# Will this change to a Trainium2 kernel pass its check?

The kernel runs 3 model parts in a row (gemma, jetmoe, whisper) on the 8 cores of one Trainium2 chip. It is written with Tile and Bass and kept as a source tree under src/, which a build step joins into one file. The check builds it, runs it in the instruction-level simulator with the race detector on, and compares the outputs with a reference. The source before the change passes.

## The change

~~~diff
--- a/src/common/plan.py
+++ b/src/common/plan.py
@@ -65,11 +65,11 @@
     "load3": _on("shared", 8192, 8704),
     "keep": _on("keep", 0, 4288),
     "temp": _on("temp", 0, 3584),
-    "w_mid": _on("slot5", 0, 18432),
-    "w_up": _on("slot7", 0, 18432),
-    "w_down": _on("slot3", 0, 18432),
-    "memT": _on("slot9", 0, 16384),
-    "kv": _on("routed", 0, 16384),
+    "memT": _on("slot3", 0, 16384),
+    "kv": _on("slot5", 0, 18432),
+    "w_mid": _on("slot7", 0, 18432),
+    "w_up": _on("slot9", 0, 16384),
+    "w_down": _on("routed", 0, 16384),
     "land": _on("slot0", 0, 16384),
     "small": _on("slot2", 0, 8192),
     "residual": _on("early", 0, 5504),
--- a/src/jetmoe/order.py
+++ b/src/jetmoe/order.py
@@ -19,6 +19,7 @@
 from src.jetmoe.routed import Pipeline, gate_section, up_section
 from src.jetmoe.shared import shared_activate, shared_gather, shared_products, shared_rows_exchange, shared_turn
 FETCHING = (PE, DVE, ACT, POOL, SP)
+EARLY_FREE = ("slot3", "slot4", "slot5", "slot6")
 def first_part(k):
     place_early(k)
     load_shared(k)
@@ -95,12 +96,12 @@
     place_send(k)
 def rows(k):
     down_section(k, k.p)
-    k.map.free("sg", "hs_all")
+    k.map.free("sg", "hs_all", *EARLY_FREE)
     shared_rows_exchange(k)
     k.arrivals = [send_rows(k, i) for i in range(LAST)]
 def last_rows(k, beside):
     last_rows_section(k, k.p, beside)
-    k.map.free(*(f"slot{i}" for i in range(RING)), "routed")
+    k.map.free(*(slot for slot in map("slot{}".format, range(RING)) if slot not in EARLY_FREE), "routed")
     k.arrivals.append(send_rows(k, LAST))
 def collect_first(k):
     for i in range(LAST):
--- a/src/schedule.py
+++ b/src/schedule.py
@@ -18,10 +18,10 @@
 from src.whisper.config import D as D_WHISPER
 from src.whisper.loads import load_first, load_third, second_loads
 from src.whisper.order import (
-    background, before_x, first_norm, first_residual, mix, mlp_half as whisper_mlp, queries, scores, second_residual,
-    self_attention, spread_vectors,
+    background_loads, before_x, first_keys, first_norm, first_residual, mix, mlp_half as whisper_mlp, queries, scores,
+    second_residual, self_attention, spread_vectors,
 )
-from src.whisper.plan import open_exchange, place_first, place_late, place_middle, place_small, place_x
+from src.whisper.plan import open_exchange, place_first, place_keys, place_late, place_middle, place_small, place_x
 def early_pieces(j, end, after=None):
     first = len(j.ring.slots)
     add_slots(j, end)
@@ -88,19 +88,21 @@
             to_everyone(k.ex, w.x_landing, slice(cols.start, cols.start + n), k.near[i][0:OWN:TB, 0, 0:n])
     rows(j)
     place_first(w)
+    place_keys(w)
     load_first(w)
     w.warm = Warm(w, j.warm.zeros)
     before_x(w)
     spread_vectors(w, [j.bank[b] for b in j.map.banks("turned")[0]])
+    first_keys(w, [j.bank[b] for b in (6, 7, 2, 3)])
     for i in range(LAST):
-        sum_batch(j, i, dummies=8 if i == 0 else 0)
+        sum_batch(j, i)
         hand_on(j, i)
     last_rows(j, second_loads(w))
     load_third(w)
     place_middle(w)
     open_exchange(w)
     collect_first(j)
-    background(w)
+    background_loads(w)
 def whisper(j, w):
     place_small(w)
     first_norm(w, lambda: last_sums(j))
--- a/src/whisper/cross_kv.py
+++ b/src/whisper/cross_kv.py
@@ -1,11 +1,17 @@
 from itertools import count
 from src.common.matmul import accumulate, affine, copy, turn
-from src.common.types import ACT, ALU, BF16, DVE, P, ts
+from src.common.types import ACT, ALU, BF16, DVE, F32, P, ts
 from src.whisper.config import HF, NF, NK
 from src.whisper.prologue import vector_units
-def transpose(k, f, half):
+def view(bank, shape, dtype):
+    size = 1
+    for n in shape[1:]:
+        size *= n
+    flat = (bank[:].bitcast(BF16) if dtype == BF16 else bank[:])[0 : shape[0], 0:size]
+    return flat if len(shape) == 2 else flat.rearrange("p (a b) -> p a b", a=shape[1])
+def transpose(k, f, half, bank):
     def unit():
-        pt = k.map.bank("memT", [P, 5, P], BF16, turn=half)
+        pt = bank([P, 5, P], BF16, half)
         k.last = turn(k.nc, k.const.ident, [(pt[:, a, :], k.mem[f][:, 5 * half + a :: NK]) for a in range(5)])
         dst = k.memT[:, 5 * half : 5 * half + 5, ts(f, P)]
         return lambda: copy(k.nc, (DVE, ACT)[half], dst, pt[:])
@@ -61,13 +67,16 @@
     return pending[0] == "T" and name[0] != "T" and pending[1] == name[1]
 def kv_units(k):
     k.kv_banks, turns = "kv", count()
-    def bank(shape):
-        return k.map.bank(k.kv_banks, shape, turn=next(turns))
+    def bank(shape, dtype=F32, half=None):
+        turn = next(turns) if half is None or k.borrowed else half
+        if k.borrowed:
+            return view(k.borrowed[turn % len(k.borrowed)], shape, dtype)
+        return k.map.bank(k.kv_banks if half is None else "memT", shape, dtype, turn)
     units = vector_units(k, bank)
     for f in range(NF):
         v = v_frames(k, f, bank)
         for n in range(2):
-            units[f"T{f}{n}"] = transpose(k, f, n)
+            units[f"T{f}{n}"] = transpose(k, f, n, bank)
             for part, unit in zip(("a", "b", ""), k_heads(k, f, n, bank)):
                 units[f"K{f}{n}{part}"] = unit
             units[f"V{f}{n}"] = v[n]
--- a/src/whisper/loads.py
+++ b/src/whisper/loads.py
@@ -13,16 +13,15 @@
 def mem(k, f):
     return whole(k.mem[f], by_tile(k.ins["mem"])[:, f])
 def load_first(k):
-    w_qkv = [whole(w, by_partition(k.ins["w_" + s])) for w, s in zip(k.w_qkv, "qkv")]
-    k.stream.section("whisper_first", [*vectors(k), *w_qkv])
+    k.stream.section("whisper_first", [*vectors(k), mem(k, 0), *halves(k.w_ck, by_partition(k.ins["w_ck"]))])
 def second_loads(k):
-    return [mem(k, 0), *halves(k.w_ck, by_partition(k.ins["w_ck"]))]
+    return [*(whole(w, by_partition(k.ins["w_" + s])) for w, s in zip(k.w_qkv, "qkv")), mem(k, 1)]
 def load_third(k):
     wo = k.ins["w_o"][:, :].rearrange("(i r) c -> r i c", r=320)
     mid = k.ins["w_o"][:, :].rearrange("(i r) c -> i r c", r=320)[:, 128:192].rearrange("i (s q) c -> i s (q c)", q=2)
     full = Load([k.w_oO], [(k.w_oO[:, 0::2], wo[0:128]), (k.w_oO[:, 1::2], wo[192:320])])
     middle = Load([k.w_oC], [(k.w_oC[:].rearrange("p q c -> p (q c)"), mid)])
-    k.stream.section("whisper_third", [mem(k, 1), mem(k, 2), full, middle, mem(k, 3)], window=[(3, 3)])
+    k.stream.section("whisper_third", [mem(k, 2), full, middle, mem(k, 3)], window=[(2, 3)])
 def middle_loads(k):
     w_cq, up_bias = whole(k.w_cq, by_partition(k.ins["w_cq"])), whole(k.b_up, as_row(k.ins["b_up"]))
     groups = [mem(k, 4), w_cq, mem(k, 5), up_bias], halves(k.w_cv, by_partition(k.ins["w_cv"]))
--- a/src/whisper/order.py
+++ b/src/whisper/order.py
@@ -25,13 +25,18 @@
     a, b = (bank[:] for bank in banks)
     feature_columns(k, k.rowsA, k.lnA, a[:, 0 : 2 * NK].rearrange("p (a n) -> p a n", n=2))()
     qkv_bias(k, b[0:T, 0 : 3 * CW].rearrange("t (n c) -> t n c", n=3))
-def background(k):
+def first_keys(k, banks):
+    k.borrowed = banks
     k.bg = Background(k, kv_units(k), reads)
+    k.bg.run("T00 T01 k_bias K00 K01")
+    k.bg.settle()
+    k.borrowed = None
+def background_loads(k):
     k.late = late_loads(k)
     k.middle = middle_loads(k)
 def first_norm(k, meanwhile):
     ln1_normalize(k)
-    k.bg.run("T00 T01")
+    k.bg.run("T10 T11")
     k.warm(3, 4)
     ln1_transpose(k)
     out = residual_columns(k)
@@ -48,7 +53,8 @@
     self_scores(k, 0)
     self_scores(k, 1)
     evacuate_v(k)
-    run("k_bias K00a K01a")
+    k.bg.settle()
+    run("K10a K11a")
     k.warm(2, 0)
     self_softmax(k, 0)
     self_softmax(k, 1)
@@ -56,40 +62,40 @@
     k.warm(1, 0)
     self_mix_o(k)
     gather_mix_o(k)
-    run("K00b")
+    run("K10b")
     self_transposes_c(k)
-    run("T10")
+    run("T20")
     self_scores(k, 2)
-    run("T11")
+    run("T21")
     self_softmax(k, 2)
-    run("K01b T20")
+    run("K11b T30")
+    k.stream.behind(k.middle[0], k.last)
     self_mix_transpose(k, (2,))
     k.warm(1, 4)
     self_mix_c(k)
     gather_mix_c(k)
     row_tables(k)
     clear_middle_head(k)
-    run("K10 K11 T21")
-    k.stream.behind(k.middle[0], k.last)
+    run("K20 K21 T31")
 def first_residual(k):
     run = k.bg.run
-    run("M0 own K20")
+    run("M0 own K30")
     k.res1 = residual(k, "residual", k.xb, 4, 0, "res1")
-    o_projection(k, lambda: run("K21 T30"), lambda: run("T31"))
+    o_projection(k, lambda: run("K31 T40"), lambda: run("T41"))
     k.stream.behind(k.middle[1], k.sums_sent)
 def queries(k):
     bg = k.bg
-    bg.run("norms K30")
-    bg.run("T40 K31")
+    bg.run("norms K40")
+    bg.loads += k.late
+    bg.run("T50 K41")
     fold_cq(k)
-    bg.loads += k.late
-    bg.run("T41 M2")
+    bg.run("T51 M2")
     spread_cq(k)
-    bg.run("K40")
+    bg.run("K50")
     swap_k(k, 0, 4)
-    bg.run("T50 T51 K41")
+    bg.run("K51")
     cross_q(k)
-    bg.run("K50 K51 M4 v_bias", load=False)
+    bg.run("M4 v_bias", load=False)
     swap_cq(k)
     cross_q_tiles(k)
     bg.settle()
--- a/src/whisper/plan.py
+++ b/src/whisper/plan.py
@@ -34,6 +34,10 @@
     k.xn = m.tile("temp", "xn", [T, D])
     k.qk = m.tile("temp", "qk", [T, 2, CW])
     k.v = m.tile("temp", "v", [T, CW])
+def place_keys(k):
+    k.memT = k.map.tile("memT", "memT", [P, NK, HF])
+    k.kn = k.map.tile("kv", "kn", [P, 2 * HF])
+    k.kco = k.map.tile("kv", "kco", [P, HF])
 def place_middle(k):
     m = k.map
     k.mem += [m.tile("w_mid", f"mem{f}", [P, D]) for f in (4, 5)]
@@ -44,11 +48,8 @@
     k.w_coC = m.tile("w_up", "w_coC", [64, 4, CW])
     k.b_up = m.tile("w_up", "b_up", [1, UP])
     k.w_down = m.tile("w_down", "w_down", [P, NM, D])
-    k.P = [m.tile(region, f"P{j}", [120, 2 * HF]) for j, region in enumerate(("w_up", "w_down"))]
-    k.memT = m.tile("memT", "memT", [P, NK, HF])
-    k.kn = m.tile("kv", "kn", [P, 2 * HF])
+    k.P = [m.tile(region, f"P{j}", [120, 2 * HF]) for j, region in enumerate(("kv", "w_down"))]
     k.vn = m.tile("kv", "vn", [P, NF, 320])
-    k.kco = m.tile("kv", "kco", [P, HF])
 def place_small(k):
     m = k.map
     k.hT = m.tile("small", "hT", [P, NK, T])
~~~

## Review

The diff moves memT, kv, w_mid, w_up and w_down to other regions in src/common/plan.py and frees slot3 to slot6 earlier in rows. What are the offsets and lengths of these regions, of slot0 to slot9, routed, temp and early?

~~~text
$ cat -n src/common/plan.py | sed -n '1,80p'
1	SBUF_BYTES = 212_832
2	BANK_BYTES = 2048
3	N_BANKS = 8
4	def _stack(base, sizes):
5	    spans = {}
6	    for name, size in sizes.items():
7	        spans[name] = (base, size)
8	        base += size
9	    return spans
10	def _end(spans, name):
11	    return sum(spans[name])
12	_GEMMA = _stack(
13	    0,
14	    {
15	        "hid0": 18432,
16	        "hid1": 18432,
17	        "hid2": 18432,
18	        "hid3": 18432,
19	        "wo": 9216,
20	        "h2": 18432,
21	        "wr": 9216,
22	        "w0": 24576,
23	        "w1": 24576,
24	        "w2": 24576,
25	        "work": 22400,
26	        "keep": 4288,
27	        "gates": 256,
28	    },
29	)
30	_ALL = {"const": (_end(_GEMMA, "gates"), 1568)}
31	_GEMMA["w1_down"] = (_GEMMA["w1"][0], 8064)
32	_GEMMA["rows"] = (_GEMMA["w2"][0], 18432)
33	_GEMMA["mine"] = (_end(_GEMMA, "rows"), 4736)
34	def _slots(*places):
35	    spans = [(_GEMMA[name][0] + offset + 8192 * i, 8192) for name, offset, count in places for i in range(count)]
36	    return {f"slot{i}": span for i, span in enumerate(spans)}
37	_JETMOE = {
38	    **_slots(("w1", 8064, 2), ("wr", 0, 1), ("hid0", 0, 2), ("hid1", 0, 2), ("hid2", 0, 2), ("hid3", 0, 2)),
39	    "shared": (_GEMMA["work"][0], 16896),
40	    "early": (_GEMMA["work"][0] + 16896, 5504),
41	    "gates": _GEMMA["gates"],
42	    "route": (_GEMMA["h2"][0], 4512),
43	    "hidden": (_GEMMA["h2"][0], 3200),
44	    "zeros": (_GEMMA["wr"][0] + 8192, 1024),
45	    "hs_all": (_GEMMA["hid3"][0] + 16384, 11264),
46	    "arrive": (_GEMMA["h2"][0], 8192),
47	    "near": (_GEMMA["h2"][0] + 8192, 10240),
48	    "xT": (_GEMMA["w0"][0], 16384),
49	    "routed": (_GEMMA["w0"][0], 16384),
50	    "rows": (_GEMMA["w0"][0] + 16384, 16256),
51	    "sg": (_GEMMA["rows"][0], 14784),
52	    "temp": (_GEMMA["mine"][0], 3584),
53	    "keep": _GEMMA["keep"],
54	    "send": (_GEMMA["work"][0], 8192),
55	    "dense_a": (_GEMMA["hid3"][0] + 16384, 11264),
56	    "dense_b": (_GEMMA["rows"][0], 11264),
57	    "dense_w": (_GEMMA["h2"][0], 18432),
58	}
59	def _on(name, offset, size):
60	    return (_JETMOE[name][0] + offset, size)
61	_WHISPER = {
62	    "x": (_end(_JETMOE, "temp"), 2560),
63	    "load1": _on("sg", 0, 18432),
64	    "load2": _on("hs_all", 0, 11264),
65	    "load3": _on("shared", 8192, 8704),
66	    "keep": _on("keep", 0, 4288),
67	    "temp": _on("temp", 0, 3584),
68	    "w_mid": _on("slot5", 0, 18432),
69	    "w_up": _on("slot7", 0, 18432),
70	    "w_down": _on("slot3", 0, 18432),
71	    "memT": _on("slot9", 0, 16384),
72	    "kv": _on("routed", 0, 16384),
73	    "land": _on("slot0", 0, 16384),
74	    "small": _on("slot2", 0, 8192),
75	    "residual": _on("early", 0, 5504),
76	    "late1": _on("rows", 0, 12288),
77	    "residual2": _on("rows", 12288, 3968),
78	    "late2": _on("arrive", 0, 8192),
79	}
80	PLAN = {"all": _ALL, "gemma": _GEMMA, "jetmoe": _JETMOE, "whisper": _WHISPER}
~~~

With the printed spans, the diff puts memT at 0 to 16384 over slot3 and slot4, kv at 18432 to 36864 over slot5 and slot6, w_mid at slot7, w_up at slot9 and w_down at routed. The map's handling of a freed parent was not in those lines. Which tiles lie in each region, w_up and w_down at 16384 included?

~~~text
$ cat -n src/whisper/plan.py | sed -n '1,80p'
1	from src.common.arena import Space
2	from src.common.types import F32, N_CORES, P
3	from src.whisper.config import CW, D, HF, NF, NK, NM, T, TC, UP
4	def place_x(k):
5	    k.x_landing = k.map.tile("x", "x", [P, D])
6	    k.x = k.x_landing[0:T, :]
7	def place_first(k):
8	    m: Space = k.map
9	    k.w_qkv = [m.tile("load1", "w_" + n, [P, NK, CW]) for n in "qkv"]
10	    k.w_ck = [m.tile("load1", f"w_ck{n}", [P, 5, 320]) for n in range(2)]
11	    k.b_qkv = m.tile("load1", "b_qkv", [1, 3, CW])
12	    k.b_ck = m.tile("load1", "b_ck", [1, 320])
13	    k.rowsO = m.tile("load1", "rowsO", [3, CW])
14	    k.b_cq = m.tile("load1", "b_cq", [1, CW])
15	    k.mem = [m.tile("load2", f"mem{f}", [P, D]) for f in range(4)]
16	    k.b_cv = m.tile("load2", "b_cv", [1, 320])
17	    k.w_oO = m.tile("load3", "w_oO", [P, N_CORES, CW])
18	    k.w_oC = m.tile("load3", "w_oC", [P, 2, CW])
19	    k.rowsA = m.tile("load3", "rowsA", [2, D])
20	    k.rowsB = m.tile("load3", "rowsB", [4, D])
21	    k.b_qkvb = m.tile("keep", "b_qkvb", [T, 3, CW])
22	    k.lnA = m.tile("keep", "lnA", [P, NK, 2], F32)
23	    k.lnB = m.tile("keep", "lnB", [P, NK, 4])
24	    k.mask = m.tile("keep", "mask", [T, T])
25	    k.second = m.tile("keep", "second", [1, 2])
26	    k.eps = m.tile("keep", "eps", [P, 1], F32)
27	    k.QA, k.QB, k.QC = (m.tile("keep", n, [P, 120]) for n in ("QA", "QB", "QC"))
28	    k.every16 = m.tile("keep", "every16", [P, 16])
29	    k.b_ckf = m.tile("keep", "b_ckf", [P, 3], F32)
30	    k.b_cvb = m.tile("keep", "b_cvb", [P, 320])
31	    k.own = m.tile("keep", "own", [80, 2, 7], F32)
32	    k.xb = m.tile("keep", "xb", [80, 2, T], F32)
33	    k.upGB = m.tile("keep", "upGB", [P, NM, 2], F32)
34	    k.xn = m.tile("temp", "xn", [T, D])
35	    k.qk = m.tile("temp", "qk", [T, 2, CW])
36	    k.v = m.tile("temp", "v", [T, CW])
37	def place_middle(k):
38	    m = k.map
39	    k.mem += [m.tile("w_mid", f"mem{f}", [P, D]) for f in (4, 5)]
40	    k.w_cq = m.tile("w_mid", "w_cq", [P, NK, CW])
41	    k.w_cv = [m.tile("w_mid", f"w_cv{n}", [P, 5, 320]) for n in range(2)]
42	    k.w_coO = m.tile("w_mid", "w_coO", [P, N_CORES, CW])
43	    k.w_up = m.tile("w_up", "w_up", [P, NK, UP])
44	    k.w_coC = m.tile("w_up", "w_coC", [64, 4, CW])
45	    k.b_up = m.tile("w_up", "b_up", [1, UP])
46	    k.w_down = m.tile("w_down", "w_down", [P, NM, D])
47	    k.P = [m.tile(region, f"P{j}", [120, 2 * HF]) for j, region in enumerate(("w_up", "w_down"))]
48	    k.memT = m.tile("memT", "memT", [P, NK, HF])
49	    k.kn = m.tile("kv", "kn", [P, 2 * HF])
50	    k.vn = m.tile("kv", "vn", [P, NF, 320])
51	    k.kco = m.tile("kv", "kco", [P, HF])
52	def place_small(k):
53	    m = k.map
54	    k.hT = m.tile("small", "hT", [P, NK, T])
55	    k.sP = m.tile("small", "sP", [T, 3, T])
56	    k.qkT = m.tile("small", "qkT", [P, 2, T])
57	    k.qkcT = m.tile("small", "qkcT", [64, 2, T])
58	    k.sPT = [m.tile("small", f"sPT{n}", [T, 2 - n, T]) for n in range(2)]
59	    k.mixO = m.tile("small", "mixO", [P, T])
60	    k.mixC = m.tile("small", "mixC", [32, T])
61	    k.s_mx, k.s_nm, k.s_sum, k.s_rl = (m.tile("small", "s_" + n, [T, 3], F32) for n in ("mx", "nm", "sum", "rl"))
62	    k.sel = m.tile("small", "sel", [120, 2, P])
63	    k.tok = m.tile("small", "tok", [120, 2, T])
64	    k.tokC = m.tile("small", "tokC", [120, TC])
65	def place_late(k):
66	    m = k.map
67	    k.PT = m.tile("late1", "PT", [P, 12, 240])
68	    k.cq_rows = m.tile("late1", "cq_rows", [2, 2, CW])
69	    k.row_of = m.tile("late1", "row_of", [2, 2, T])
70	    k.cq_gb = m.tile("late1", "cq_gb", [T, 2, CW], F32)
71	    k.cq = m.tile("late1", "cq", [T, CW])
72	    k.c_mx, k.c_nm, k.c_rl = (m.tile("late1", n, [120, 2], F32) for n in ("c_mx", "c_nm", "c_rl"))
73	    k.c_sum = m.tile("late1", "c_sum", [120, 3], F32)
74	    k.c_R = m.tile("late1", "c_R", [120, 2, T])
75	    k.c_RC = m.tile("late1", "c_RC", [120, TC])
76	    k.norm = m.tile("late1", "norm", [P, T + TC], F32)
77	    k.cmixO = m.tile("late1", "cmixO", [P, T])
78	    k.cmixC = m.tile("late1", "cmixC", [64, TC])
79	    k.res3 = m.tile("late1", "res3", [T, CW], F32)
80	    k.spread3 = m.tile("late2", "spread3", [P, 2, T], F32)
~~~

The printed plan gives the byte spans. The diff also edits src/whisper/order.py, adding first_keys and shifting the run lists from first_norm to queries. In what order do the background units, the loads and the later sections stand before the change?

~~~text
$ cat -n src/whisper/order.py | sed -n '1,80p'
1	from src.common.order import Background, look_back
2	from src.common.spread import feature_columns
3	from src.whisper.columns import co_projection, o_projection, residual
4	from src.whisper.config import CW, NK, T
5	from src.whisper.cross_attn import (
6	    cross_mix, cross_norm, cross_out, cross_q, cross_q_tiles, cross_qc_tile, cross_scores, cross_softmax,
7	    cross_spread, cross_transpose, fold_cq, spread_cq, swap_cq,
8	)
9	from src.whisper.cross_kv import kv_units, reads, swap_k, swap_v
10	from src.whisper.layer_norm import ln1_normalize, ln1_transpose
11	from src.whisper.loads import late_loads, middle_loads
12	from src.whisper.mlp import (
13	    down, exchange_partials, final_residual, fold_up, fold_up_columns, gather_output, mlp, reduce_columns, store,
14	)
15	from src.whisper.prologue import clear_middle_head, constants, core_registers, qkv_bias, residual_columns, row_tables
16	from src.whisper.self_attn import (
17	    evacuate_qk, evacuate_v, gather_mix_c, gather_mix_o, project_qkv, self_mix_c, self_mix_o, self_mix_transpose,
18	    self_scores, self_softmax, self_transposes, self_transposes_c, swap_c,
19	)
20	def before_x(k):
21	    k.nc.scalar.preload_act_table_set("natural_log_exp_and_others")
22	    constants(k)
23	    core_registers(k)
24	def spread_vectors(k, banks):
25	    a, b = (bank[:] for bank in banks)
26	    feature_columns(k, k.rowsA, k.lnA, a[:, 0 : 2 * NK].rearrange("p (a n) -> p a n", n=2))()
27	    qkv_bias(k, b[0:T, 0 : 3 * CW].rearrange("t (n c) -> t n c", n=3))
28	def background(k):
29	    k.bg = Background(k, kv_units(k), reads)
30	    k.late = late_loads(k)
31	    k.middle = middle_loads(k)
32	def first_norm(k, meanwhile):
33	    ln1_normalize(k)
34	    k.bg.run("T00 T01")
35	    k.warm(3, 4)
36	    ln1_transpose(k)
37	    out = residual_columns(k)
38	    project_qkv(k, 0)
39	    project_qkv(k, 1)
40	    out()
41	    evacuate_qk(k)
42	    swap_c(k)
43	    project_qkv(k, 2)
44	    meanwhile()
45	def self_attention(k):
46	    run = k.bg.run
47	    self_transposes(k)
48	    self_scores(k, 0)
49	    self_scores(k, 1)
50	    evacuate_v(k)
51	    run("k_bias K00a K01a")
52	    k.warm(2, 0)
53	    self_softmax(k, 0)
54	    self_softmax(k, 1)
55	    self_mix_transpose(k, (0, 1))
56	    k.warm(1, 0)
57	    self_mix_o(k)
58	    gather_mix_o(k)
59	    run("K00b")
60	    self_transposes_c(k)
61	    run("T10")
62	    self_scores(k, 2)
63	    run("T11")
64	    self_softmax(k, 2)
65	    run("K01b T20")
66	    self_mix_transpose(k, (2,))
67	    k.warm(1, 4)
68	    self_mix_c(k)
69	    gather_mix_c(k)
70	    row_tables(k)
71	    clear_middle_head(k)
72	    run("K10 K11 T21")
73	    k.stream.behind(k.middle[0], k.last)
74	def first_residual(k):
75	    run = k.bg.run
76	    run("M0 own K20")
77	    k.res1 = residual(k, "residual", k.xb, 4, 0, "res1")
78	    o_projection(k, lambda: run("K21 T30"), lambda: run("T31"))
79	    k.stream.behind(k.middle[1], k.sums_sent)
80	def queries(k):
~~~

The diff of src/schedule.py shows background, which builds Background, called after the last rows before the change; lines 28 to 78 show T and K units run beside self-attention, and behind(middle[0], k.last) at line 73, which the diff moves to just after T30. These lines did not show what the units wait on. From the diff's queries hunk: what do lines 80 to 133 run?

~~~text
$ cat -n src/whisper/order.py | sed -n '80,135p'
80	def queries(k):
81	    bg = k.bg
82	    bg.run("norms K30")
83	    bg.run("T40 K31")
84	    fold_cq(k)
85	    bg.loads += k.late
86	    bg.run("T41 M2")
87	    spread_cq(k)
88	    bg.run("K40")
89	    swap_k(k, 0, 4)
90	    bg.run("T50 T51 K41")
91	    cross_q(k)
92	    bg.run("K50 K51 M4 v_bias", load=False)
93	    swap_cq(k)
94	    cross_q_tiles(k)
95	    bg.settle()
96	    swap_k(k, 4, 6)
97	    k.kv_banks = "kv_last"
98	    k.res2 = residual(k, "residual2", k.x1f, 5, 2, "res2", more=6)
99	def value(k, f, load=True):
100	    k.bg.run("V%d0 V%d1" % (f, f), load=load)
101	    k.bg.settle()
102	    swap_v(k, f, f + 1)
103	def scores(k):
104	    k.bg.run("V00 V01 V10 V11")
105	    k.bg.settle()
106	    swap_v(k, 0, 2)
107	    cross_scores(k, 0)
108	    cross_qc_tile(k)
109	    cross_softmax(k, 0)
110	    value(k, 2)
111	    cross_scores(k, 1)
112	    cross_softmax(k, 1)
113	    k.nc.scalar.preload_act_table_set("gelu_apprx_tanh_and_others")
114	    value(k, 3)
115	    value(k, 4, load=False)
116	    cross_norm(k, 0)
117	    value(k, 5, load=False)
118	def mix(k):
119	    for j, g in ((0, 0), (1, 0), (0, 1), (1, 1)):
120	        cross_transpose(k, j, g)
121	    k.warm(1, 6)
122	    cross_mix(k, [(g, f) for g in range(2) for f in range(4)] + [(0, 4), (1, 4)], first=True)
123	    cross_norm(k, 1)
124	    cross_spread(k)
125	    k.warm(1, 6)
126	    cross_mix(k, [(0, 5), (1, 5)], last=True)
127	    cross_out(k)
128	def second_residual(k):
129	    fold_up(k)
130	    co_projection(k, lambda: k.warm(2, 3))
131	    fold_up_columns(k)
132	    k.stream.behind(k.bg.loads, k.sums_sent)
133	    final_residual(k)
134	    k.warm(7, 6)
135	def mlp_half(k):
~~~

Lines 83 to 132 run 'T40 K31' before bg.loads takes k.late, and line 132 puts the rest of bg.loads behind k.sums_sent; the loads of w_up and w_down were not shown. Line 1 imports Background from src/common/order.py, where the diff's settle and load lead. How does run consume loads, hold pending evacuations and use reads?

~~~text
$ cat -n src/common/order.py | sed -n '1,70p'
1	from concourse import mybir
2	from src.common.types import P
3	def run(steps, count=None):
4	    while count is None or count > 0:
5	        try:
6	            next(steps)
7	        except StopIteration:
8	            return
9	        if count is not None:
10	            count -= 1
11	def start_after(tc, what, earlier, reason="keep bulk loads out of the exchange's way"):
12	    data = mybir.DependencyInfo(mybir.DependencyClass.Sync, mybir.DependencyReason.DATA)
13	    tc.add_manual_dep(what, earlier.ins.name, data, reason=reason)
14	def ignore(tc, later, earlier, reason):
15	    for one in earlier:
16	        tc.declare_no_dep(later.ins, one.ins, reason=reason)
17	def look_back(nc, tiles):
18	    nc.sync.keepalive_nop([nc.sync.lower_ap(tile[:]) for tile in tiles])
19	WIDTH = 512
20	def make_zeros(k, region):
21	    zeros = k.map.tile(region, "zeros", [P, WIDTH])
22	    k.nc.vector.memset(zeros[:], 0.0)
23	    return zeros
24	class Warm:
25	    def __init__(self, k, zeros, place=None):
26	        self.k, self.zeros = k, zeros
27	        self.place = place or (lambda bank: k.map.bank(bank, [P, WIDTH]))
28	    def __call__(self, count, bank):
29	        out, zeros = self.place(bank), self.zeros
30	        for _ in range(count):
31	            self.k.nc.tensor.matmul(out[:], zeros[:, 0:P], zeros[:], start=True, stop=True)
32	class Background:
33	    def __init__(self, k, units, needs):
34	        self.k, self.units, self.needs = k, units, needs
35	        self.evacuate, self.pending = None, ""
36	        self.loads = []
37	    def run(self, names, load=True):
38	        for name in names.split():
39	            assert not self.pending or not self.needs(name, self.pending), (name, self.pending)
40	            after = self.units.pop(name)()
41	            self.settle()
42	            self.evacuate, self.pending = after, name
43	            if self.loads and load:
44	                self.k.stream.behind([self.loads.pop(0)], self.k.last)
45	    def settle(self):
46	        if self.evacuate:
47	            self.evacuate()
48	        self.evacuate, self.pending = None, ""
~~~

Lines 37 to 44 pop one load per unit run with load true, set it behind k.last, and settle only the previous unit. With queries and scores the old lists pop 14 entries after k.late joins, and so do the new ones. From the diff's hunk in src/whisper/loads.py: how many groups do late_loads and middle_loads hold, in what order, into which tiles?

~~~text
$ cat -n src/whisper/loads.py | sed -n '1,60p'
1	from src.common.stream import Load, as_row, by_partition, by_tile, whole
2	from src.whisper.config import NK, NM
3	def vectors(k):
4	    first = [(k.rowsA[n : n + 1], s) for n, s in enumerate(("g_a", "b_a"))]
5	    first += [(k.b_qkv[:, n], "b_" + s) for n, s in enumerate("qkv")] + [(k.b_ck[:], "b_ck")]
6	    norms = [(k.rowsB[n : n + 1], s) for n, s in enumerate(("g_c", "b_c", "g_m", "b_m"))]
7	    rest = [(k.rowsO[n : n + 1], s) for n, s in enumerate(("b_o", "b_co", "b_down"))]
8	    rest += [(k.b_cv[:], "b_cv"), (k.b_cq[:], "b_cq")]
9	    groups = (([k.rowsA, k.b_qkv, k.b_ck], first), ([k.rowsB], norms), ([k.rowsO, k.b_cv, k.b_cq], rest))
10	    return [Load(tiles, [(dst, as_row(k.ins[s])) for dst, s in rows]) for tiles, rows in groups]
11	def halves(tiles, src):
12	    return [whole(tile, src[:, 5 * n : 5 * n + 5]) for n, tile in enumerate(tiles)]
13	def mem(k, f):
14	    return whole(k.mem[f], by_tile(k.ins["mem"])[:, f])
15	def load_first(k):
16	    w_qkv = [whole(w, by_partition(k.ins["w_" + s])) for w, s in zip(k.w_qkv, "qkv")]
17	    k.stream.section("whisper_first", [*vectors(k), *w_qkv])
18	def second_loads(k):
19	    return [mem(k, 0), *halves(k.w_ck, by_partition(k.ins["w_ck"]))]
20	def load_third(k):
21	    wo = k.ins["w_o"][:, :].rearrange("(i r) c -> r i c", r=320)
22	    mid = k.ins["w_o"][:, :].rearrange("(i r) c -> i r c", r=320)[:, 128:192].rearrange("i (s q) c -> i s (q c)", q=2)
23	    full = Load([k.w_oO], [(k.w_oO[:, 0::2], wo[0:128]), (k.w_oO[:, 1::2], wo[192:320])])
24	    middle = Load([k.w_oC], [(k.w_oC[:].rearrange("p q c -> p (q c)"), mid)])
25	    k.stream.section("whisper_third", [mem(k, 1), mem(k, 2), full, middle, mem(k, 3)], window=[(3, 3)])
26	def middle_loads(k):
27	    w_cq, up_bias = whole(k.w_cq, by_partition(k.ins["w_cq"])), whole(k.b_up, as_row(k.ins["b_up"]))
28	    groups = [mem(k, 4), w_cq, mem(k, 5), up_bias], halves(k.w_cv, by_partition(k.ins["w_cv"]))
29	    return [[piece for load in group for piece in load.pieces] for group in groups]
30	def late_loads(k):
31	    ins = k.ins
32	    wco = ins["w_co"][:, :].rearrange("(i r) c -> r i c", r=320)
33	    wup = by_partition(ins["w_up"])
34	    wd = by_partition(ins["w_down"])
35	    co = [(k.w_coO[:, 0::2], wco[0:128]), (k.w_coO[:, 1::2], wco[192:320]), (k.w_coC[:], wco[128:192])]
36	    up = [(k.w_up[:, a : a + 1], wup[:, a : a + 1]) for a in range(NK)]
37	    down = [(k.w_down[:, m, lo : lo + 640], wd[:, m, lo : lo + 640]) for m in range(NM) for lo in (0, 640)]
38	    return co + up + down
~~~

late_loads holds co 3, then up and down pieces. The count from the diff: k.late joins before T50 K41 T51 M2 K50 K51, 6 pops, with 8 in scores, so 14 as before. Open: slot3 to slot6 read after the free in rows; banks 6, 7, 2, 3 in use; stream order. From the jetmoe/order.py hunk: which code uses ring slots, LAST and banks?

~~~text
$ grep -rnE 'slots|RING|LAST\b|bank\[|\.banks?\(|def (down|last_rows|add_slots|sum_batch|hand_on|send_rows|collect)' src/jetmoe
src/jetmoe/dispatch.py:17:    bank = k.bank[k.map.banks("x_turned")[(b, h) == (TB - 1, 1)]]
src/jetmoe/dispatch.py:18:    return bank[:].bitcast(BF16).rearrange("p (j t) -> p j t", j=ND // 2)
src/jetmoe/dispatch.py:26:    return SUMS.one([k.bank[b] for b in k.map.banks("gathered")], j)
src/jetmoe/dispatch.py:43:    out = k.bank[k.map.banks("gathered")[-1]][:, 2 * STRIDE : 2 * STRIDE + CAP]
src/jetmoe/dispatch.py:54:            ignore(k.tc, done, k.squares, "the slots' scales come from the squares already")
src/jetmoe/down.py:6:    COMPLETE, CUT_BANKS, DOWN, DOWN_BANKS, GROUPS, LAST, NF, N_BANKS, N_GROUPS, N_PIECES, PER_BANK, SEND_BEHIND, SUMS, TB,
src/jetmoe/down.py:9:from src.jetmoe.routed import slots_matmul
src/jetmoe/down.py:11:def down_place(blk):
src/jetmoe/down.py:13:def down_matmul(k, w, fb, blk):
src/jetmoe/down.py:15:    return slots_matmul(
src/jetmoe/down.py:16:        k, SUMS.one(k.bank[b:], slot), w, k.hid[:, fb, :],
src/jetmoe/down.py:19:def down_order(n):
src/jetmoe/down.py:28:def down_pieces(k, p, pieces):
src/jetmoe/down.py:47:    sums = SUMS.of_bank(k.bank[b], n)
src/jetmoe/down.py:64:        tb = k.bank[b][:].bitcast(BF16)
src/jetmoe/down.py:71:    src, dst = k.bank[TURN_BANKS[g][u]][:].bitcast(BF16)[:, 0:width], k.y_send[i][:, u, at : at + width]
src/jetmoe/down.py:76:def piece_slots(k, first, end):
src/jetmoe/down.py:78:def down_section(k, p):
src/jetmoe/down.py:84:        (p.full[1], 1): [b[4], b[5], k.hid, *piece_slots(k, 0, FIRST)],
src/jetmoe/down.py:102:def last_rows_section(k, p, beside):
src/jetmoe/down.py:106:        (p.rows[3], 2): [k.y_send[LAST], k.yw, k.const.ident, b[6], b[7]],
src/jetmoe/down.py:107:        (p.full[3], 1): [k.hid, *piece_slots(k, FIRST, len(DOWN))],
src/jetmoe/config.py:29:RING = 11
src/jetmoe/config.py:37:LAST = 2
src/jetmoe/overflow.py:38:    return k.bank[k.map.banks("dense")[n]]
src/jetmoe/overflow.py:95:    k.warm(FETCH_PAD, k.map.banks("dense")[0])
src/jetmoe/route.py:39:def number_slots(k):
src/jetmoe/route.py:41:    k.route_ps = k.map.bank("route", [P, 512])
src/jetmoe/route.py:70:def load_slots_in_use(k):
src/jetmoe/route.py:71:    (k.n_slots,) = load_values(k, k.starts[0:1, E : E + 1], [PE], 16, CAP, CLAMPED)
src/jetmoe/shared.py:6:    return k.bank[k.map.banks("shared")[b]]
src/jetmoe/shared.py:16:        return nc.scalar.activation(sg[:], bank[:, 0:FSL], AF.Silu, scale=rs)
src/jetmoe/shared.py:18:        out, up = hs[:].rearrange("p (j i) -> p j i", j=FSJ), by_block(bank[:, FSL : 2 * FSL])
src/jetmoe/shared.py:27:    return k.bank[k.map.banks("shared_turned")[b % 2]][:].bitcast(BF16)[:, 0 : 2 * P]
src/jetmoe/shared.py:45:    banks = k.map.banks("shared_rows")
src/jetmoe/shared.py:46:    return k.bank[banks[b % len(banks)]][:, 0:DSL]
src/jetmoe/order.py:6:from src.jetmoe.config import BLOCKS_BEFORE, LAST, ND, RING, TB
src/jetmoe/order.py:16:    count_routed, load_window_starts, make_tables, number_slots, owner_totals, pick_mine,
src/jetmoe/order.py:27:    k.warm = Warm(k, make_zeros(k, "zeros"), lambda bank: k.bank[bank])
src/jetmoe/order.py:32:    number_slots(k)
(69 lines in all)
~~~

The grep pointed to src/jetmoe/down.py: line 84 reads piece_slots 0 to FIRST in down_section, line 107 reads FIRST to len(DOWN) in last_rows_section, RING is 11 and LAST is 2. Uses of slots and banks elsewhere stay open. Which pieces of the ring and which banks do the two sections hold?

~~~text
$ cat -n src/jetmoe/down.py | sed -n '43,122p'
43	        return
44	    nc, b = k.nc, CUT_BANKS[g][name]
45	    at, n = DOWN_BANKS[b]
46	    getattr(nc, name).wait_ge(p.full[g], 1)
47	    sums = SUMS.of_bank(k.bank[b], n)
48	    for c in range(N_CORES):
49	        src = sums[:, :, bass.ds(k.start_of[c], WIN)].rearrange("p a (u r) -> p a u r", u=2)
50	        dst = k.yw[:, at : at + n, :, c, :]
51	        last = nc.vector.tensor_copy(dst, src) if name == "vector" else nc.scalar.copy(dst, src)
52	    last.then_inc(p.cut[g], 1)
53	def turn_windows(k, p, g):
54	    nc, ident = k.nc, k.const.ident
55	    first, n = GROUPS[g]
56	    nc.tensor.wait_ge(p.cut[g], len(CUT_BANKS[g]))
57	    if g == 0:
58	        nc.tensor.wait_ge(p.sent, TB)
59	    elif TURN_BANKS[g] == TURN_BANKS[g - 1]:
60	        nc.tensor.wait_ge(p.rows[g - 1], 2)
61	    elif g == 1:
62	        nc.tensor.wait_ge(p.cut[0], len(CUT_BANKS[0]))
63	    for u, b in enumerate(TURN_BANKS[g]):
64	        tb = k.bank[b][:].bitcast(BF16)
65	        for a in range(n):
66	            mm = nc.tensor.transpose(tb[:, ts(a, P)], k.yw[:, first + a, u].rearrange("p s r -> p (s r)"), ident[:])
67	            p.signal(mm, *[p.turned[g]] * (a == n - 1))
68	def copy_rows(k, p, g, name):
69	    u, width = ("vector", "scalar").index(name), GROUPS[g][1] * P
70	    i, at = in_batch(g)
71	    src, dst = k.bank[TURN_BANKS[g][u]][:].bitcast(BF16)[:, 0:width], k.y_send[i][:, u, at : at + width]
72	    step(getattr(k.nc, name), [(p.turned[g], u + 1)], lambda: copy(k.nc, (DVE, ACT)[u], dst, src), p.rows[g])
73	FIRST = COMPLETE[1] + 1
74	SHARED_BEHIND = {n: n - 1 for n in range(1, TB + 1)}
75	TURN_BEHIND = COMPLETE[0] + 2
76	def piece_slots(k, first, end):
77	    return k.ring.holding(2 * N_PIECES + first, 2 * N_PIECES + end)
78	def down_section(k, p):
79	    b = k.bank
80	    done = {
81	        (p.sent, TB): [k.s_send, k.hs_all, k.wsd],
82	        (p.rows[0], 2): [k.y_send[0], b[6], b[7]],
83	        (p.rows[1], 2): [k.y_send[1], b[0], b[1], b[2], b[3], k.yw, k.const.ident],
84	        (p.full[1], 1): [b[4], b[5], k.hid, *piece_slots(k, 0, FIRST)],
85	    }
86	    with critical(k, "down", done):
87	        for n in range(FIRST):
88	            down_pieces(k, p, [n])
89	            if n in SHARED_BEHIND:
90	                see_hidden(k, p, N_BANKS)
91	                shared_down_products(k, p, SHARED_BEHIND[n])
92	            if n == TURN_BEHIND:
93	                turn_windows(k, p, 0)
94	        turn_windows(k, p, 1)
95	        take_shared_rows(k, p)
96	        for name in ("vector", "scalar"):
97	            for g in (0, 1):
98	                cut_windows(k, p, g, name)
99	            for g in (0, 1):
100	                copy_rows(k, p, g, name)
101	        k.nc.gpsimd.wait_ge(p.freed, SEND_BEHIND)
102	def last_rows_section(k, p, beside):
103	    b = k.bank
104	    loads, queue = k.stream.listed(beside)
105	    done = loads | {
106	        (p.rows[3], 2): [k.y_send[LAST], k.yw, k.const.ident, b[6], b[7]],
107	        (p.full[3], 1): [k.hid, *piece_slots(k, FIRST, len(DOWN))],
108	        (p.cut[2], 1): [b[4]],
109	        (p.cut[3], 1): [b[5]],
110	    }
111	    with critical(k, "last_rows", done):
112	        down_pieces(k, p, range(FIRST, len(DOWN)))
113	        k.nc.sync.wait_ge(p.freed, 2 * N_PIECES + FIRST + 1)
114	        k.stream.issue(queue, ())
115	        k.warm(4, TURN_BANKS[2][0])
116	        for g in (2, 3):
117	            turn_windows(k, p, g)
118	        for name in ("vector", "scalar"):
119	            for g in (2, 3):
120	                cut_windows(k, p, g, name)
121	            for g in (2, 3):
122	                copy_rows(k, p, g, name)
~~~

down_section holds pieces 0 to FIRST, last_rows_section pieces FIRST to len(DOWN) and banks 4 to 7; ring slot numbers and queue contents were not in those lines. The diff frees slot3 to slot6 between the two. From down.py lines 6 and 73: what are N_PIECES, COMPLETE, DOWN and the bank groups, so that slot numbers modulo RING can be worked out?

~~~text
$ cat -n src/jetmoe/config.py | sed -n '18,97p'
18	EPS = 1e-5
19	CAP = 168
20	WIN = 32
21	STRIDE = 170
22	PER_BANK = 3
23	SUMS = Accumulators(PER_BANK, CAP, STRIDE)
24	N_BANKS = 8
25	UNIT = 2048
26	PIECE = 2 * UNIT
27	N_PIECES = ND * F // PIECE
28	BLOCKS_PER_PIECE = PIECE // P
29	RING = 11
30	EARLY = 5
31	BLOCKS_BEFORE = 11
32	GROUPS = ((0, 6), (6, 4), (10, 3), (13, 3))
33	N_GROUPS = len(GROUPS)
34	DOWN_BANKS = ((0, 3), (3, 3), (6, 2), (8, 2), (10, 3), (13, 3))
35	CUT_BANKS, TURN_BANKS, SUM_BANKS = (BANKS["jetmoe"][name] for name in ("cut", "turned", "sums"))
36	BATCHES = ((0,), (1,), (2, 3))
37	LAST = 2
38	IN_SBUF = (2, 4, 8)
39	DOWN = (
40	    [(r, 2, 0, 16) for r in range(0, 10, 2)]
41	    + [(r, 4, 0, 6) for r in range(10, 22, 4)]
42	    + [(r, 6, 6, 4) for r in range(10, 22, 6)]
43	    + [(r, 4, 10, 6) for r in range(10, 22, 4)]
44	)
45	COMPLETE = (7, 9, 12, 12)
46	SEND_BEHIND = 2 * N_PIECES + COMPLETE[1]
47	def input_shard_spec():
48	    return {
49	        "w_gate": (EIGHT, None, None),
50	        "w_up": (EIGHT, None, None),
51	        "w_down": (EIGHT, None, None),
52	        "w_sg": (None, EIGHT),
53	        "w_su": (None, EIGHT),
54	        "w_sd": (None, EIGHT),
55	    }
56	def batch_columns(i):
57	    first, (last, n) = GROUPS[BATCHES[i][0]][0], GROUPS[BATCHES[i][-1]]
58	    return slice(first * P, (last + n) * P)
59	def batch_width(i):
60	    return batch_columns(i).stop - batch_columns(i).start
61	def in_batch(g):
62	    i = next(i for i, groups in enumerate(BATCHES) if g in groups)
63	    return i, GROUPS[g][0] * P - batch_columns(i).start
~~~

config.py shows 13 DOWN pieces, FIRST 10, RING 11, so with 22 earlier pieces (ND and F unseen) last_rows would hold indices 32 to 34, likely slots 10, 0, 1, not 3 to 6. TURN_BANKS values were not shown. From loads.py line 1: how does src/common/stream.py order section, window, listed, issue and behind, which carry mem and w_qkv?

~~~text
$ cat -n src/common/stream.py | sed -n '25,104p'
25	        self.turns = sems.many("load", N_SEMS)
26	        self.began = sems.one("stream_began")
27	        self.turn = 0
28	    def _listed(self, load, counts, done):
29	        for dst, src in load.pieces:
30	            sem = self.turns[self.turn % N_SEMS]
31	            self.turn += 1
32	            counts[sem] = counts.get(sem, 0) + 16
33	            done.setdefault((sem, counts[sem]), []).extend(load.tiles)
34	            yield sem, counts[sem], dst, src
35	    def section(self, name, loads, after=None, window=()):
36	        done, queue = self.listed(loads)
37	        with critical(self, name, done) as section:
38	            if after is not None:
39	                start_after(self.tc, section, after)
40	            if (self.began, 1) in done:
41	                self.nc.sync.nop().then_inc(self.began, 1)
42	            self.issue(queue, window)
43	    def listed(self, loads):
44	        counts, done, queue = {}, {}, []
45	        for load in loads:
46	            if isinstance(load, Load):
47	                queue.extend(self._listed(load, counts, done))
48	            else:
49	                done.setdefault((self.began, 1), []).extend(load.listed())
50	                queue.append(load)
51	        return done, queue
52	    def issue(self, queue, window):
53	        sync, landed = self.nc.sync, []
54	        for item in queue:
55	            if not isinstance(item, tuple):
56	                item.load(sync)
57	                continue
58	            sem, value, dst, src = item
59	            in_flight = [n for first, n in window if len(landed) >= max(first, n)]
60	            if in_flight:
61	                sync.wait_ge(*landed[-in_flight[-1]])
62	            if len(landed) >= N_SEMS:
63	                sync.wait_ge(*landed[-N_SEMS])
64	            sync.dma_start(out=dst, in_=src).then_inc(sem, 16)
65	            landed.append((sem, value))
66	    def behind(self, pieces, earlier):
67	        for n, (dst, src) in enumerate(pieces):
68	            load = self.nc.sync.dma_start(out=dst, in_=src)
69	            if n == 0:
70	                start_after(self.tc, load.ins, earlier)
71	    def aside(self, engine, pieces):
72	        for dst, src in pieces:
73	            engine.dma_start(out=dst, in_=src)
~~~

stream.py takes semaphores in turn; the diff makes the sections 18, 4 and 5 pieces instead of 18, 3 and 6, and both window settings begin at landed 3. What clears the counts between sections stays open. From import line 1 of src/whisper/plan.py: how does Space treat free, two placements in kv, overlap with slot3 to slot6, and bank names?

~~~text
$ cat -n src/common/arena.py | sed -n '1,80p'
1	from src.common.plan import BANKS, BANK_BYTES, N_BANKS, PLAN, SBUF_BYTES
2	from src.common.types import BF16, F32, I32
3	_BYTES = {BF16: 2, F32: 4, I32: 4}
4	_ALIGN = 32
5	def bytes_of(shape, dtype):
6	    size = _BYTES[dtype]
7	    for n in shape[1:]:
8	        size *= n
9	    return -(-size // _ALIGN) * _ALIGN
10	class Arena:
11	    def __init__(self, sbuf, psum):
12	        self.sbuf, self.psum = sbuf, psum
13	        self.claims = {}
14	        self.names = set()
15	        self.bank_tiles = 0
16	    def claim(self, layer, region):
17	        key = layer, region
18	        if key not in self.claims:
19	            start, size = PLAN[layer][region]
20	            assert start % _ALIGN == 0 and start + size <= SBUF_BYTES, key
21	            for other, (lo, hi, _) in self.claims.items():
22	                assert start + size <= lo or hi <= start, f"{key} lies on {other}, which is not free"
23	            self.claims[key] = [start, start + size, 0]
24	        return self.claims[key]
25	    def tile(self, layer, region, name, shape, dtype):
26	        claim, size = self.claim(layer, region), bytes_of(shape, dtype)
27	        start, end, used = claim
28	        assert start + used + size <= end, f"{layer} {region}: no room for {name}, {used} + {size} of {end - start}"
29	        assert (layer, name) not in self.names, f"two tiles of {layer} are named {name}"
30	        self.names.add((layer, name))
31	        claim[2] += size
32	        return self.sbuf.tile(list(shape), dtype, name=f"{layer}_{name}", offset=start + used)
33	    def bank(self, layer, bank, shape, dtype, name):
34	        assert 0 <= bank and bank + -(-bytes_of(shape, dtype) // BANK_BYTES) <= N_BANKS
35	        self.bank_tiles += 1
36	        return self.psum.tile(list(shape), dtype, name=f"{layer}_{name}_{self.bank_tiles}", offset=bank * BANK_BYTES)
37	class Space:
38	    def __init__(self, arena, layer):
39	        self.arena, self.layer = arena, layer
40	    def tile(self, region, name, shape, dtype=BF16):
41	        return self.arena.tile(self.layer, region, name, shape, dtype)
42	    def tiles(self, region, specs):
43	        return {name: self.tile(region, name, *spec) for name, *spec in specs}
44	    def free(self, *regions):
45	        for region in regions:
46	            del self.arena.claims[self.layer, region]
47	    def banks(self, what):
48	        return BANKS[self.layer][what]
49	    def bank(self, what, shape, dtype=F32, turn=0):
50	        bank = BANKS[self.layer].get(what, what)
51	        bank = bank[turn % len(bank)] if isinstance(bank, tuple) else bank
52	        return self.arena.bank(self.layer, bank, shape, dtype, what)
~~~

arena.py checks overlap against claims still present and deletes a claim on free; kv may be filled in two places, and slot7 begins at 36864, where kv ends. Still open: critical, ring.holding, vector_units, BANKS. From the diff's cross_kv hunk: which banks, inputs and output tiles do T and K units use, and does view fit their shapes?

~~~text
$ cat -n src/whisper/cross_kv.py | sed -n '6,84p'
6	def transpose(k, f, half):
7	    def unit():
8	        pt = k.map.bank("memT", [P, 5, P], BF16, turn=half)
9	        k.last = turn(k.nc, k.const.ident, [(pt[:, a, :], k.mem[f][:, 5 * half + a :: NK]) for a in range(5)])
10	        dst = k.memT[:, 5 * half : 5 * half + 5, ts(f, P)]
11	        return lambda: copy(k.nc, (DVE, ACT)[half], dst, pt[:])
12	    return unit
13	def k_heads(k, f, n, bank):
14	    cell = {}
15	    dst, bias = k.kn[:, HF * n + 128 * f : HF * n + 128 * f + 128], k.b_ckf[:, n : n + 1]
16	    cols = slice(192 * n, 192 * n + 128)
17	    def multiply(half):
18	        pairs = [(k.w_ck[half][:, a, cols], k.memT[:, 5 * half + a, ts(f, P)]) for a in range(5)]
19	        k.last = accumulate(k.nc, cell["ps"][:], pairs, first=half == 0, last=half == 1)
20	    def first():
21	        cell["ps"] = bank([P, P])
22	        multiply(0)
23	    def second():
24	        multiply(1)
25	        ps = cell["ps"]
26	        if n == 0:
27	            return lambda: k.nc.vector.tensor_scalar(out=dst, in0=ps[:], scalar1=bias, scalar2=None, op0=ALU.add)
28	        return lambda: affine(k.nc, ACT, dst, ps[:], 1.0, bias)
29	    def whole():
30	        first()
31	        return second()
32	    return first, second, whole
33	def k_middle(k, f, bank):
34	    def unit():
35	        ps = bank([P, P])
36	        for a in range(NK):
37	            for b in range(2):
38	                k.nc.tensor.matmul(
39	                    ps[64 * b : 64 * b + 64, :], lhsT=k.w_ck[a // 5][:, a % 5, 128:192],
40	                    rhs=k.memT[:, a, ts(f + b, P)], start=a == 0, stop=a == NK - 1,
41	                )
42	        def out():
43	            for b in range(2):
44	                half = slice(64 * b, 64 * b + 64)
45	                affine(k.nc, ACT, k.kco[0:64, ts(f + b, P)], ps[half, :], 1.0, k.b_ckf[half, 2:3])
46	        return out
47	    return unit
48	def v_frames(k, f, bank):
49	    cell = {}
50	    def pairs(half):
51	        return [(k.memT[:, 5 * half + a, ts(f, P)], k.w_cv[half][:, a, :]) for a in range(5)]
52	    def first():
53	        cell["ps"] = bank([P, 320])
54	        k.last = accumulate(k.nc, cell["ps"][:], pairs(0), last=False)
55	    def second():
56	        ps = cell["ps"]
57	        k.last = accumulate(k.nc, ps[:], pairs(1), first=False)
58	        return lambda: k.nc.vector.tensor_tensor(out=k.vn[:, f, :], in0=ps[:], in1=k.b_cvb[:], op=ALU.add)
59	    return first, second
60	def reads(name, pending):
61	    return pending[0] == "T" and name[0] != "T" and pending[1] == name[1]
62	def kv_units(k):
63	    k.kv_banks, turns = "kv", count()
64	    def bank(shape):
65	        return k.map.bank(k.kv_banks, shape, turn=next(turns))
66	    units = vector_units(k, bank)
67	    for f in range(NF):
68	        v = v_frames(k, f, bank)
69	        for n in range(2):
70	            units[f"T{f}{n}"] = transpose(k, f, n)
71	            for part, unit in zip(("a", "b", ""), k_heads(k, f, n, bank)):
72	                units[f"K{f}{n}{part}"] = unit
73	            units[f"V{f}{n}"] = v[n]
74	        if f % 2 == 0:
75	            units[f"M{f}"] = k_middle(k, f, bank)
76	    return units
77	def swap_k(k, lo, hi):
78	    at = slice(128 * lo, 128 * hi)
79	    def moves(par):
80	        other = (1 - par) * HF
81	        return [
82	            (1, [(k.kx[:, at], k.kn[:, other + 128 * lo : other + 128 * hi]), (k.kcr[0:64, at], k.kco[0:64, at])])
83	        ]
84	    k.ex.swap(moves).wait()
~~~

cross_kv.py shows T banks 5 by 128 BF16 and K banks 128 by 128 F32, both inside a 2048-byte bank, so view fits; M4 reads memT of frames 4 and 5, and swap_k 0 to 4 needs M0 and M2; own settles M0 and K50 settles M2. Critical, ring.holding, vector_units and BANKS were not read. Does the changed kernel pass the check?

## Verdict

1. The change moves memT to slot3-slot4 and kv to slot5-slot6, frees these slots in rows, and runs T00, T01, k_bias, K00, K01 before sum_batch in banks 6, 7, 2, 3.
2. Memory: memT ends at 16384, kv at 36864, where slot7 begins. down.py:84 lists pieces 0 to 9 as done with p.full[1]; line 107 keeps 10 to 12. With 22 earlier pieces and RING 11 these are likely slots 10, 0, 1. ring.holding was not read: open, but light.
3. Banks: down.py:82-83 end the use of 6, 7 at p.rows[0] and of 2, 3 at p.rows[1]. last_rows (106) takes 6, 7 again; first_keys settles before it. The entry waits of critical were not read: open.
4. Loads: sections go from 18, 3, 6 pieces to 18, 4, 5, the same 27. At stream.py:59 both windows begin at landed 3. How counts clear was not read: open.
5. Reads: the assertion at common/order.py:39 holds in each new list; M2 is settled by K50 before swap_k 0 to 4, and the late settle covers T11 before K10a.
6. Late loads: T50, K41, T51, M2, K50, K51 make 6 pops, scores 8, so 14 as before. The 3 co and, likely, 10 w_up pieces are issued before fold_up.
7. The risk that weighs most is step 3; it likely comes out ordered by Tile's tracking of the bank tiles.

Forecast: passes.

## The check

~~~text
tile_stack_gemma_jetmoe_whisper_b.py: 50 modules, 3297 lines
Relative error of output 0 in the simulator: 7.878e-03
Relative error of output 1 in the simulator: 8.922e-03
Relative error of output 2 in the simulator: 1.004e-02
1 passed
~~~

## What the pass rests on

The check passed. Steps 2, 3 and 4 of the verdict stay unproved. The count of 14 pops against the co and w_up pieces rests on the place where bg.loads takes k.late, since line 132 leaves the rest behind sums_sent after fold_up. From order.py lines 12 and 129: does fold_up in src/whisper/mlp.py read the whole of w_up?

~~~text
$ cat -n src/whisper/mlp.py | sed -n '1,50p'
1	from src.common.exchange import dealt
2	from src.common.handover import store_on_root
3	from src.common.matmul import accumulate, copy, product, scaled_sum, turn
4	from src.common.norms import rsqrt, sum_of_shares, variance
5	from src.common.spread import SplitSpread, split
6	from src.common.steps import critical, step
7	from src.common.types import ACT, AF, ALU, DVE, F32, P, SP
8	from src.whisper.config import CW, EPS, NK, NM, T, UP
9	def fold_up(k):
10	    k.map.free("temp")
11	    k.up_rows = [k.map.tile("temp", f"up_rows{n}", [2, UP]) for n in range(2)]
12	    for n, cols in enumerate((slice(0, 512), slice(512, UP))):
13	        ps = k.map.bank("up_rows", [2, cols.stop - cols.start], turn=n)
14	        pairs = [(k.lnB[:, a, 2:4], k.w_up[:, a, cols]) for a in range(NK)]
15	        accumulate(k.nc, ps[:], pairs + [(k.second[:], k.b_up[:, cols])])
16	        split(k.nc, *(rows[:, cols] for rows in k.up_rows), ps[:])
17	def fold_up_columns(k):
18	    ps = k.map.bank("upgb", [P, NM, 2])
19	    for m in range(NM):
20	        accumulate(k.nc, ps[:, m, :], [(rows[:, m::NM], k.const.ident[0:2, 0:2]) for rows in k.up_rows])
21	    copy(k.nc, ACT, k.upGB[:], ps[:])
22	def mlp(k):
23	    nc, spread = k.nc, SplitSpread(k, k.diag3, k.spread3, "spread3")
24	    ups = [k.map.bank("up", [P, T], turn=m) for m in range(NM)]
25	    def up(m):
26	        accumulate(nc, ups[m][:], [(k.w_up[:, a, m::NM], k.X2[:, a, :]) for a in range(NK)])
27	    def center(m):
28	        scaled_sum(nc, k.pre[:, m, :], k.spread3[:, 0, :], k.upGB[:, m, 0:1], ups[m][:])
29	    def gelu(m):
30	        eng = nc.gpsimd if m % 2 else nc.vector
31	        eng.tensor_tensor(out=k.pre[:, m, :], in0=k.pre[:, m, :], in1=k.spread3[:, 1, :], op=ALU.mult)
32	        nc.scalar.activation(
33	            out=k.hid[:, m, :], in_=k.pre[:, m, :], func=AF.Gelu_apprx_tanh, bias=k.upGB[:, m, 1:2], scale=1.0
34	        )
35	    up(0)
36	    up(1)
37	    tot, nmean = sum_of_shares(k, k.ST2, k.map.tile("late1", "ln3_tot", [T, 4], F32))
38	    spread.hi(0, nmean, ACT)
39	    var = variance(nc, tot, EPS)
40	    rstd = k.map.tile("late1", "ln3_rstd", [T, 1], F32)[:]
41	    rsqrt(k, rstd, var)
42	    spread.lo(0, nmean)
43	    spread.multiply(0)
44	    up(2)
45	    spread.hi(1, rstd)
46	    spread.lo(1, rstd)
47	    spread.out(0)
48	    center(0)
49	    spread.multiply(1)
50	    spread.out(1)
~~~

fold_up reads w_up for every a in range(NK) through accumulate at lines 14 and 15 of src/whisper/mlp.py; those lines did not name its engine. The w_up pieces must be issued before it. Following NK and bg.loads: what is NK, and which lines now fill, skip or drain bg.loads in src/whisper?

~~~text
$ grep -rnE '\bN[KM]\b.*= |^D = |^D,|bg\.loads|load=|bg\.run\(|w_up\[|run\("' src/whisper
src/whisper/config.py:3:D = 1280
src/whisper/config.py:4:NK = 10
src/whisper/config.py:9:NM = 5
src/whisper/mlp.py:14:        pairs = [(k.lnB[:, a, 2:4], k.w_up[:, a, cols]) for a in range(NK)]
src/whisper/mlp.py:26:        accumulate(nc, ups[m][:], [(k.w_up[:, a, m::NM], k.X2[:, a, :]) for a in range(NK)])
src/whisper/mlp.py:71:            dn[b][:, j - lo, :], lhsT=k.w_down[:, m, j::NK], rhs=k.hid[:, m, :], start=m == 0 and j == lo,
src/whisper/order.py:31:    k.bg.run("T00 T01 k_bias K00 K01")
src/whisper/order.py:39:    k.bg.run("T10 T11")
src/whisper/order.py:57:    run("K10a K11a")
src/whisper/order.py:65:    run("K10b")
src/whisper/order.py:67:    run("T20")
src/whisper/order.py:69:    run("T21")
src/whisper/order.py:71:    run("K11b T30")
src/whisper/order.py:79:    run("K20 K21 T31")
src/whisper/order.py:82:    run("M0 own K30")
src/whisper/order.py:84:    o_projection(k, lambda: run("K31 T40"), lambda: run("T41"))
src/whisper/order.py:88:    bg.run("norms K40")
src/whisper/order.py:89:    bg.loads += k.late
src/whisper/order.py:90:    bg.run("T50 K41")
src/whisper/order.py:92:    bg.run("T51 M2")
src/whisper/order.py:94:    bg.run("K50")
src/whisper/order.py:96:    bg.run("K51")
src/whisper/order.py:98:    bg.run("M4 v_bias", load=False)
src/whisper/order.py:105:def value(k, f, load=True):
src/whisper/order.py:106:    k.bg.run("V%d0 V%d1" % (f, f), load=load)
src/whisper/order.py:110:    k.bg.run("V00 V01 V10 V11")
src/whisper/order.py:121:    value(k, 4, load=False)
src/whisper/order.py:123:    value(k, 5, load=False)
src/whisper/order.py:138:    k.stream.behind(k.bg.loads, k.sums_sent)
src/whisper/loads.py:35:    up = [(k.w_up[:, a : a + 1], wup[:, a : a + 1]) for a in range(NK)]
~~~

NK is 10, so 3 co and 10 w_up pieces, 13, must leave bg.loads before fold_up; lines 89 to 110 pop 6 and then V00 to V31, 8, which is 14. With k.late joined after T50 and K41, as the old place behind fold_cq would do, 12 leave. Does the kernel then fail at the read of the tenth w_up piece?

The place of bg.loads += k.late in src/whisper/order.py, before T50 and K41, guards the issue of the whole of w_up before fold_up. Placed after fold_cq, the units T51, M2, K50, K51 and V00 to V31 pop 4 + 8 = 12 loads, 3 of co and 9 of w_up. The piece w_up[:, 9:10] then stays in bg.loads until line 138, behind sums_sent, after fold_up has read it. Nothing written through w_up lies there then, so the kernel should fail with a bad read.

~~~diff
--- a/src/whisper/order.py
+++ b/src/whisper/order.py
@@ -86,9 +86,9 @@
 def queries(k):
     bg = k.bg
     bg.run("norms K40")
-    bg.loads += k.late
     bg.run("T50 K41")
     fold_cq(k)
+    bg.loads += k.late
     bg.run("T51 M2")
     spread_cq(k)
     bg.run("K50")
~~~

The build likely succeeds, and the simulator stops with a bad read: the matmul of fold_up reads the columns of whisper_w_up for a equal to 9 before their load, reported as uninitialized or potentially conflicting.

~~~text
tile_stack_gemma_jetmoe_whisper_b.py: 50 modules, 3297 lines
E   concourse.bass_interp.WorkerFailure: Worker process crashed during simulation: 3 (exit code 1), 4 (exit code 1), 5 (exit code 1), 6 (exit code 1)
E   Worker 3 raised RuntimeError: Attempt to read data for sbuf tensor whisper_w_up_7709 (id: 346) accessed memory that's potentially conflicting with
E     - jetmoe_slot10_4434 (debug: Some(OpDebugInfo(OpDebugInfoData { op_name: None, tensorizer_id: None, filename: Some("tile_stack_gemma_jetmoe_whisper_b.py"), lineno: Some(213), bass_funcname: Some("common_arena__Arena.tile"), kernel_name: Some("test_tile_stack_gemma_jetmoe_whisper_b:timed_kernel"), 
E    [len(self.mem_ids) = 428]
E   caused by RuntimeError: in instruction I-10675: OpDebugInfo(OpDebugInfoData { op_name: None, tensorizer_id: None, filename: Some("tile_stack_gemma_jetmoe_whisper_b.py"), lineno: Some(637), bass_funcname: Some("common_matmul__accumulate"), kernel_name: Some("test_tile_stack_gemma_jetmoe_whisper_b:timed_kernel"), 
E   (The other workers' errors are in this exception's `raised`, and on stderr.)
1 failed
~~~

## Why

In src/whisper/order.py the changed queries puts bg.loads += k.late before T50 and K41. T50, K41, T51, M2, K50 and K51, then eight V units in scores, each issue one load, 14 in all, so the 3 co and 10 w_up pieces are issued before fold_up reads w_up in src/whisper/mlp.py. With that line moved after fold_cq, 12 are issued; the run stopped when accumulate read whisper_w_up over bytes of jetmoe_slot10, the second half of its new region. The message names neither fold_up nor the piece; the count points to the tenth. The runs do not isolate the early freeing of slot3 to slot6, the borrowed banks or the load sections. In these runs the kernel held when 14 load-issuing units stood between the joining of k.late and fold_up, and failed with 12, one short of the 13 co and w_up pieces.

Read before the verdict: src/common/plan.py:1-80, src/whisper/plan.py:1-80, src/whisper/order.py:1-80, src/whisper/order.py:80-135, src/common/order.py:1-70, src/whisper/loads.py:1-60, src/jetmoe/down.py:43-122, src/jetmoe/config.py:18-97, src/common/stream.py:25-104, src/common/arena.py:1-80, src/whisper/cross_kv.py:6-84.
